# Will this change to a Trainium2 kernel pass its check?

The kernel runs 3 model parts in a row (vitl, musicgen, llama1b) on the 8 cores of one Trainium2 chip. It is written with Tile and Bass and kept as a source tree under src/, which a build step joins into one file. The check builds it, runs it in the instruction-level simulator with the race detector on, and compares the outputs with a reference. The source before the change passes.

## The change

~~~diff
--- a/src/common/vectors.py
+++ b/src/common/vectors.py
@@ -10,10 +10,8 @@
             self.at[name] = slice(n, n + src.shape[1])
             n += src.shape[1]
     def load(self, engine):
-        with self.k.section(f"{self.layer}_vectors") as s:
-            for name, src in self.spec:
-                s.sp(engine.dma_start(out=self.raw[:, self.at[name]], in_=src, allow_slow_non_contiguous=True), 16)
-            s.rest(self.raw)
+        for name, src in self.spec:
+            engine.dma_start(out=self.raw[:, self.at[name]], in_=src, allow_slow_non_contiguous=True)
     def widen(self):
         with self.k.section(f"{self.layer}_widen") as s:
             s.dve(self.k.nc.vector.tensor_copy(out=self.wide[:], in_=self.raw[:]))
--- a/src/schedule.py
+++ b/src/schedule.py
@@ -40,67 +40,53 @@
 def stages(k, v, m, l, outs):
     first, second = k.half
     x, llama = k.x, l.loads()
-    products = [vitl_mlp.products(v), *mg_prepare.products(m)]
-    v.first.load(k.nc.scalar)
-    vitl_enter.load(k, v)
-    consts.build(k)
-    k.stream.pump(v.loads(), "vitl_load")
-    vitl_enter.load_own(k, v)
-    v.vec.load(k.nc.sync)
-    m.vec.load(k.nc.sync)
-    l.vec.load(k.nc.sync)
-    k.stream.pump(m.loads(), "mg_load")
-    k.stream.pump(llama[0:2], "llama_load0")
-    consts.preload(k, F.Exp)
-    vitl_enter.norm(k, v)
-    v.first.widen()
-    vitl_enter.flip(k, v)
-    vitl_enter.heads(k, v, 0)
-    vitl_enter.heads(k, v, 1)
+    enter(k, v, m, l, llama)
     vitl_attn.rows(k, v, 0)
     vitl_attn.mix(k, v, 0)
     x.scatter_half(first)
     vitl_attn.rows(k, v, 1)
-    fold.products(k, "fold", products)
+    fold.products(k, "vitl_fold", [vitl_mlp.products(v)])
+    v.vec.widen()
+    fold.biases(k, "vitl_fold_out", [vitl_mlp.products(v)])
     vitl_own.after_attention(k, v, 0)
     x.normed(first)
-    v.vec.widen()
-    m.vec.widen()
-    fold.biases(k, "fold_out", products)
     vitl_mlp.prepare(k, v)
     vitl_attn.mix(k, v, 1)
     x.scatter_half(second)
     consts.preload(k, F.Sigmoid)
+    fold.products(k, "mg_fold", mg_prepare.products(m))
     k.stream.pump(llama[2:4], "llama_load2", behind=[first.norm])
     vitl_mlp.up(k, v, 0)
     vitl_mlp.down(k, v, 0)
     x.scatter_half(first)
     vitl_own.after_attention(k, v, 1)
     x.normed(second)
-    mg_prepare.heads(k, m)
+    m.vec.widen()
+    fold.biases(k, "mg_fold_out", mg_prepare.products(m))
     vitl_own.result(k, v, 0)
     x.normed(first)
     x.result(first, first.rows, 6)
+    mg_prepare.heads(k, m)
     vitl_mlp.up(k, v, 1)
-    vitl_mlp.down(k, v, 1)
-    x.scatter_half(second)
     consts.preload(k, F.Exp)
     k.stream.pump(llama[4:6], "llama_load4", behind=[first.norm])
     mg_attn.rows(k, m, 0)
+    vitl_mlp.down(k, v, 1)
+    x.scatter_half(second)
     mg_attn.mix(k, m, 0)
     x.scatter_half(first)
     vitl_own.result(k, v, 1)
     x.normed(second)
     x.result(second, second.rows, 6)
-    mg_prepare.source(k, m)
     mg_own.after_attention(k, m, 0)
     x.normed(first)
+    mg_prepare.source(k, m)
     mg_prepare.later(k, m)
     mg_attn.rows(k, m, 1)
+    k.stream.pump(llama[6:9], "llama_load6", behind=[first.norm])
+    mg_cross.rows(k, m, 0)
     mg_attn.mix(k, m, 1)
     x.scatter_half(second)
-    k.stream.pump(llama[6:9], "llama_load6", behind=[first.norm])
-    mg_cross.rows(k, m, 0)
     mg_cross.mix(k, m, 0)
     x.scatter_half(first)
     mg_own.after_attention(k, m, 1)
@@ -109,12 +95,11 @@
     mg_own.after_cross(k, m, 0)
     x.normed(first)
     mg_cross.rows(k, m, 1)
-    mg_cross.mix(k, m, 1)
-    x.scatter_half(second)
-    consts.preload(k, F.Gelu_apprx_tanh)
     k.stream.pump(llama[9:12], "llama_load9", behind=[first.norm])
     store(k, outs[0], 1, second.rows)
     mg_mlp.up(k, m, 0)
+    mg_cross.mix(k, m, 1)
+    x.scatter_half(second)
     mg_mlp.down(k, m, 0)
     x.scatter_half(first)
     mg_own.after_cross(k, m, 1)
@@ -123,10 +108,10 @@
     mg_own.result(k, m, 0)
     x.result(first, first.rows1, 4)
     mg_mlp.up(k, m, 1)
+    consts.preload(k, F.Silu)
+    llama_rows.flip(k, l)
     mg_mlp.down(k, m, 1)
     x.scatter_half(second)
-    consts.preload(k, F.Silu)
-    llama_rows.flip(k, l)
     llama_rows.pick(k, l)
     store(k, outs[1], 0, first.rows1)
     llama_rows.scale(k, l)
@@ -142,4 +127,21 @@
         x.gather(6 + q, l.y[q][:], l.all[:, q, :])
     for q in (0, 1):
         k.nc.sync.dma_start(out=outs[2][:, 1024 * q : 1024 * q + 1024], in_=l.all[:, q, :])
+def enter(k, v, m, l, llama):
+    v.first.load(k.nc.scalar)
+    vitl_enter.load(k, v)
+    consts.build(k)
+    k.stream.pump(v.loads(), "vitl_load")
+    v.vec.load(k.nc.scalar)
+    k.stream.pump(m.loads(), "mg_load")
+    k.stream.pump(llama[0:2], "llama_load0")
+    consts.preload(k, F.Exp)
+    vitl_enter.norm(k, v)
+    vitl_enter.load_own(k, v)
+    m.vec.load(k.nc.gpsimd)
+    l.vec.load(k.nc.gpsimd)
+    v.first.widen()
+    vitl_enter.flip(k, v)
+    vitl_enter.heads(k, v, 0)
+    vitl_enter.heads(k, v, 1)
 
--- a/src/vitl/enter.py
+++ b/src/vitl/enter.py
@@ -9,10 +9,10 @@
         k.nc.sync.dma_start(out=p.x[c][:], in_=p.ins["x"][128 * c : 128 * c + 128, :])
 def load_own(k, p):
     nc = k.nc
-    pid = nc.sync.partition_id()
+    pid = nc.gpsimd.partition_id()
     for c in range(4):
         rows = p.ins["x"][96 * c : 96 * c + 96, :]
-        nc.sync.dma_start(out=p.xown[c // 2][12 * (c % 2) : 12 * (c % 2) + 12, :], in_=rows[k.ds(pid * 12, 12), :])
+        nc.gpsimd.dma_start(out=p.xown[c // 2][12 * (c % 2) : 12 * (c % 2) + 12, :], in_=rows[k.ds(pid * 12, 12), :])
 def norm(k, p):
     nc = k.nc
     with k.section("vitl_norm") as s:
~~~

## Review

The change moves loads between queues, reorders the schedule, splits the fold and drops a section in src/common/vectors.py. What does src/schedule.py hold before the change: the plans and order around the moved calls?

~~~text
$ cat -n src/schedule.py | sed -n '1,80p'
1	import concourse.bass as bass
2	from concourse import mybir
3	from src.common import consts, fold
4	from src.common.core import Core
5	from src.common.exchange import Exchange
6	from src.common.ops import F
7	from src.common.stream import Stream
8	from src.common.work import Attn, Half
9	from src.llama1b import down as llama_down
10	from src.llama1b import gate as llama_gate
11	from src.llama1b import rows as llama_rows
12	from src.llama1b.plan import Plan as LlamaPlan
13	from src.musicgen import attn as mg_attn
14	from src.musicgen import cross as mg_cross
15	from src.musicgen import mlp as mg_mlp
16	from src.musicgen import own as mg_own
17	from src.musicgen import prepare as mg_prepare
18	from src.musicgen.plan import Plan as MgPlan
19	from src.vitl import attn as vitl_attn
20	from src.vitl import enter as vitl_enter
21	from src.vitl import mlp as vitl_mlp
22	from src.vitl import own as vitl_own
23	from src.vitl.plan import Plan as VitlPlan
24	E = mybir.EngineType
25	def store(k, out, h, rows):
26	    for t in (0, 1):
27	        at = 96 * (2 * h + t)
28	        k.nc.sync.dma_start(out=out[at : at + 96, :], in_=rows[:, t, :])
29	def run(tc, ins, outs):
30	    k = Core(tc, ins, outs)
31	    k.ds = bass.ds
32	    k.stream = Stream(k)
33	    k.half = [Half(k, h) for h in (0, 1)]
34	    k.attn = Attn(k)
35	    v, m, l = VitlPlan(k), MgPlan(k), LlamaPlan(k)
36	    k.x = Exchange(k, [t for w in k.half for t in (*w.recv, w.norm, w.rows, w.rows1)])
37	    with tc.manual_schedule(engines={E.Activation, E.DVE, E.Pool, E.SP}):
38	        stages(k, v, m, l, outs)
39	    k.x.close()
40	def stages(k, v, m, l, outs):
41	    first, second = k.half
42	    x, llama = k.x, l.loads()
43	    products = [vitl_mlp.products(v), *mg_prepare.products(m)]
44	    v.first.load(k.nc.scalar)
45	    vitl_enter.load(k, v)
46	    consts.build(k)
47	    k.stream.pump(v.loads(), "vitl_load")
48	    vitl_enter.load_own(k, v)
49	    v.vec.load(k.nc.sync)
50	    m.vec.load(k.nc.sync)
51	    l.vec.load(k.nc.sync)
52	    k.stream.pump(m.loads(), "mg_load")
53	    k.stream.pump(llama[0:2], "llama_load0")
54	    consts.preload(k, F.Exp)
55	    vitl_enter.norm(k, v)
56	    v.first.widen()
57	    vitl_enter.flip(k, v)
58	    vitl_enter.heads(k, v, 0)
59	    vitl_enter.heads(k, v, 1)
60	    vitl_attn.rows(k, v, 0)
61	    vitl_attn.mix(k, v, 0)
62	    x.scatter_half(first)
63	    vitl_attn.rows(k, v, 1)
64	    fold.products(k, "fold", products)
65	    vitl_own.after_attention(k, v, 0)
66	    x.normed(first)
67	    v.vec.widen()
68	    m.vec.widen()
69	    fold.biases(k, "fold_out", products)
70	    vitl_mlp.prepare(k, v)
71	    vitl_attn.mix(k, v, 1)
72	    x.scatter_half(second)
73	    consts.preload(k, F.Sigmoid)
74	    k.stream.pump(llama[2:4], "llama_load2", behind=[first.norm])
75	    vitl_mlp.up(k, v, 0)
76	    vitl_mlp.down(k, v, 0)
77	    x.scatter_half(first)
78	    vitl_own.after_attention(k, v, 1)
79	    x.normed(second)
80	    mg_prepare.heads(k, m)
~~~

The stages run inside manual_schedule for Activation, DVE, Pool and SP (line 37). What do section, sp, dve and rest do in src/common/core.py, the file that defines Core?

~~~text
$ cat -n src/common/core.py | sed -n '1,45p'
1	from concourse import mybir
2	from src.common.arena import Arena
3	from src.common.banks import Banks
4	ENGINES = ("pe", "act", "dve", "pool", "sp")
5	SETS = 8
6	class Count:
7	    def __init__(self, sem):
8	        self.sem, self.n = sem, 0
9	    def __call__(self, ins, by=1):
10	        ins.then_inc(self.sem, by)
11	        self.n += by
12	        return self.n
13	class Section:
14	    def __init__(self, core, name):
15	        self.core, self.name, self.done, self.others = core, name, {}, []
16	        turn = core.turn % SETS
17	        core.turn += 1
18	        self.pe, self.act, self.dve, self.pool, self.sp = (Count(s) for s in core.sets[turn])
19	    def __enter__(self):
20	        self.guard = self.core.tc.tile_critical(name=self.name, done=self.done)
21	        self.guard.__enter__()
22	        return self
23	    def ends(self, count, *tensors):
24	        self.done.setdefault((count.sem, count.n), []).extend(t[:] for t in tensors)
25	    def rest(self, *tensors):
26	        self.others += [t[:] for t in tensors]
27	    def __exit__(self, *exc):
28	        for count in (self.pe, self.act, self.dve, self.pool, self.sp):
29	            if count.n:
30	                self.done.setdefault((count.sem, count.n), []).extend(self.others)
31	        return self.guard.__exit__(*exc)
32	class Core:
33	    FOLD_BANK = 3
34	    def __init__(self, tc, ins, outs):
35	        self.tc, self.nc, self.ins, self.outs = tc, tc.nc, ins, outs
36	        self.arena, self.banks = Arena(tc.nc), Banks(tc.nc)
37	        self.sets = [[tc.alloc_semaphore(f"s{i}_{e}") for e in ENGINES] for i in range(SETS)]
38	        self.turn = 0
39	    def section(self, name):
40	        return Section(self, name)
41	    def tensors_of(self, *views, but=()):
42	        found = {v.tensor.name: v.tensor for v in (x[:] for x in views)}
43	        for t in but:
44	            found.pop(t[:].tensor.name, None)
45	        return list(found.values())
~~~

Section takes one of 8 semaphore sets by turn (core.py lines 4-18 and 37). What do fold.products and fold.biases in src/common/fold.py keep between them, and in which bank, now that the fold is split in two?

~~~text
$ cat -n src/common/fold.py | sed -n '1,32p'
1	from src.common.ops import A, group
2	def products(k, name, parts):
3	    nc, bank = k.nc, k.banks[k.FOLD_BANK]
4	    with k.section(name) as s:
5	        col = 0
6	        for weights, vec, bias, out, more in parts:
7	            for w in weights:
8	                for m in range(w.shape[2] // 128):
9	                    group(k, s, bank[:, col : col + 1], [(w[:, j, 128 * m : 128 * m + 128], vec.bf16(bias)[:, j : j + 1]) for j in range(8)])
10	                    col += 1
11	            s.rest(*weights, vec.raw)
12	        s.rest(bank)
13	def biases(k, name, parts):
14	    nc, bank, col = k.nc, k.banks[k.FOLD_BANK], 0
15	    with k.section(name) as s:
16	        for weights, vec, bias, out, more in parts:
17	            src = bank[:, col : col + out.shape[1]]
18	            col += out.shape[1]
19	            if more is None:
20	                s.dve(nc.vector.tensor_copy(out=out[:], in_=src))
21	            else:
22	                s.dve(nc.vector.tensor_tensor(out=out[:], in0=src, in1=vec[more], op=A.add))
23	                s.rest(vec.wide)
24	            s.ends(s.dve, out)
25	        s.rest(bank)
26	def scale(k, name, weights, vec, gain):
27	    with k.section(name) as s:
28	        for w in weights:
29	            for j in range(8):
30	                s.dve(k.nc.vector.tensor_scalar(out=w[:, j, :], in0=w[:, j, :], scalar1=vec[gain][:, j : j + 1], scalar2=None, op0=A.mult))
31	            s.ends(s.dve, w)
32	        s.rest(vec.wide)
~~~

core.py line 33 and fold.py line 3 put the fold products in bank 3, read back by biases from column 0. What do src/common/banks.py indices and groups name, and which half holds bank 3?

~~~text
$ cat -n src/common/banks.py | sed -n '1,12p'
1	from src.common.ops import BF16, F32
2	class Banks:
3	    def __init__(self, nc):
4	        self.t = [nc.alloc_psum_tensor(f"bank{i}", [128, 512], F32) for i in range(8)]
5	    def of(self, half, tile, i):
6	        return self.t[4 * half + 2 * tile + i]
7	    def half(self, half):
8	        return self.t[4 * half : 4 * half + 4]
9	    def __getitem__(self, i):
10	        return self.t[i]
11	def b16(bank):
12	    return bank[:].bitcast(BF16)
~~~

What tiles does src/common/work.py give to each half and share through Attn, now that attention of one half crosses other stages?

~~~text
$ cat -n src/common/work.py | sed -n '1,28p'
1	from src.common.norm import Moments
2	from src.common.ops import BF16, F32, HALF, OWN, TILE
3	class Half:
4	    def __init__(self, k, h):
5	        place, self.h = k.arena.place, h
6	        tiles = lambda region, name: [place(region, f"{name}{2 * h + t}", [TILE, 1024], BF16, at=(2 * h + t) * 2048) for t in (0, 1)]
7	        self.send, self.recv = tiles("send", "send"), tiles("recv", "recv")
8	        self.rows = place("vitl_rows", f"vitl_rows{h}", [TILE, 2, 1024], BF16)
9	        self.rows1 = place("mg_rows", f"mg_rows{h}", [TILE, 2, 1024], BF16)
10	        self.norm = place("norm", f"norm{h}", [TILE, 2, 1024], BF16)
11	        self.hT = place("hT", f"hT{h}", [128, 8, HALF], BF16)
12	        self.qT = place("heads", f"qT{h}", [128, HALF], BF16)
13	        self.kT = place("heads", f"kT{h}", [128, HALF], BF16)
14	        self.v = place("heads", f"v{h}", [TILE, 2, 128], BF16)
15	        self.mixT = place("heads", f"mixT{h}", [128, HALF], BF16)
16	        self.hidT = place("hid", f"hidT{h}", [128, 4, HALF], BF16)
17	        self.yn = place("send", f"yn{h}", [OWN, 1024], BF16, at=4096 * h)
18	        self.top = place("own", f"top{h}", [OWN, 1024], BF16)
19	        self.low = place("own", f"low{h}", [OWN, 1024], BF16)
20	        self.moments = Moments(k, "const", f"m{h}")
21	class Attn:
22	    def __init__(self, k):
23	        place = k.arena.place
24	        self.probs = [place("probs", f"probs{t}", [TILE, 2, 384], BF16) for t in (0, 1)]
25	        self.flipT = [place("flipT", f"flipT{t}", [128, 768], BF16) for t in (0, 1)]
26	        self.peak, self.total, self.inv = ([place("const", f"{n}{t}", [TILE, 2], F32) for t in (0, 1)] for n in ("peak", "total", "inv"))
27	    def rows(self):
28	        return *self.probs, *self.peak, *self.total, *self.inv
~~~

What do products, prepare, up and down of src/vitl/mlp.py read and write, and in which banks?

~~~text
$ cat -n src/vitl/mlp.py | sed -n '1,37p'
1	from src.common.flip import flip_half
2	from src.common import fold
3	from src.common.mlp import down_half, up_half
4	from src.common.ops import A, F
5	from src.vitl.config import GATE
6	def products(p):
7	    return [p.up], p.vec, "b_m", p.bup, "bup"
8	def prepare(k, p):
9	    with k.section("vitl_gate_bias") as s:
10	        s.dve(k.nc.vector.tensor_scalar(out=p.bgate[:], in0=p.bup[:], scalar1=GATE, scalar2=None, op0=A.mult))
11	        s.rest(p.bup, p.bgate)
12	    fold.scale(k, "vitl_scale", [p.up], p.vec, "g_m")
13	def up(k, p, h):
14	    w, nc, freed = k.half[h], k.nc, {}
15	    with k.section(f"vitl_up{h}") as s:
16	        d, a = flip_half(k, s, w)
17	        nc.tensor.wait_ge(s.dve.sem, d)
18	        nc.tensor.wait_ge(s.act.sem, a)
19	        def act(s, w, m, bank):
20	            gate = p.gate[m % 2]
21	            nc.scalar.wait_ge(s.pe.sem, s.pe.n)
22	            if m >= 2:
23	                nc.scalar.wait_ge(s.dve.sem, freed[m - 2])
24	            n = s.act(nc.scalar.activation(out=gate[:], in_=bank, func=F.Sigmoid, bias=p.bgate[:, m : m + 1], scale=GATE))
25	            if m % 2:
26	                nc.vector.wait_ge(s.act.sem, n)
27	                for i in (m - 1, m):
28	                    src = k.banks.of(w.h, m // 2, 1)[:, 192 * (i % 2) : 192 * (i % 2) + 192]
29	                    freed[i] = s.dve(nc.vector.scalar_tensor_tensor(out=w.hidT[:, i, :], in0=src, scalar=p.bup[:, i : i + 1], in1=p.gate[i % 2][:], op0=A.add, op1=A.mult))
30	        up_half(k, s, w, p.up, act)
31	        s.ends(s.dve, w.hidT)
32	        s.rest(w.norm, w.hT, p.up, p.bgate, p.bup, *p.gate, k.consts.ident, *k.banks.half(h))
33	def down(k, p, h):
34	    w = k.half[h]
35	    with k.section(f"vitl_down{h}") as s:
36	        down_half(k, s, w, p.down)
37	        s.rest(w.hidT, p.down, *k.banks.half(h))
~~~

What do products, heads, source and later of src/musicgen/prepare.py need, and what do they overwrite?

~~~text
$ cat -n src/musicgen/prepare.py | sed -n '1,26p'
1	from src.common.banks import b16
2	from src.common import fold
3	from src.common.ops import F, group
4	def source(k, p):
5	    nc, bank = k.nc, k.banks[k.FOLD_BANK]
6	    with k.section("mg_source") as s:
7	        b = b16(bank)
8	        for j in range(6):
9	            n = s.pe(nc.tensor.transpose(b[:, 128 * j : 128 * j + 128], p.mem[:, j::6], k.consts.ident[:]))
10	        nc.scalar.wait_ge(s.pe.sem, n)
11	        n = s.act(nc.scalar.activation(out=p.memT[:].rearrange("p j t -> p (j t)"), in_=b[:, 0:768], func=F.Copy))
12	        nc.tensor.wait_ge(s.act.sem, n)
13	        group(k, s, bank[:, 0:128], [(p.ck[:, j, :], p.memT[:, j, :]) for j in range(6)])
14	        n = group(k, s, bank[:, 128:256], [(p.memT[:, j, :], p.cv[:, j, :]) for j in range(6)])
15	        nc.vector.wait_ge(s.pe.sem, n)
16	        s.dve(nc.vector.tensor_copy(out=p.kT[:], in_=bank[:, 0:128]))
17	        s.dve(nc.vector.tensor_copy(out=p.v[:], in_=bank[:, 128:256]))
18	        s.dve(nc.vector.memset(p.zero[:], 0.0))
19	        s.rest(p.mem, p.memT, p.ck, p.cv, p.kT, p.v, p.zero, k.consts.ident, bank)
20	def products(p):
21	    return [([p.wq, p.wk, p.wv], p.vec, "b_a", p.bias, None), ([p.cq], p.vec, "b_c", p.cbias, None), ([p.up], p.vec, "b_m", p.ubias, None)]
22	def heads(k, p):
23	    fold.scale(k, "mg_scale_a", [p.wq, p.wk, p.wv], p.vec, "g_a")
24	def later(k, p):
25	    fold.scale(k, "mg_scale_c", [p.cq], p.vec, "g_c")
26	    fold.scale(k, "mg_scale_m", [p.up], p.vec, "g_m")
~~~

The fold bank is bank 3, banks.half(0) is banks 0 to 3, and vitl_mlp.up(0) reads banks.of(0,1,1), which is bank 3. Attn has one set of probs for both halves. What does src/common/mlp.py write in these banks?

~~~text
$ cat -n src/common/mlp.py | sed -n '1,13p'
1	from src.common.mix import send_tile
2	from src.common.ops import group, tile
3	def up_half(k, s, w, weight, act):
4	    for pair in (0, 1):
5	        bank = k.banks.of(w.h, pair, 1)
6	        for i in (0, 1):
7	            m = 2 * pair + i
8	            group(k, s, bank[:, 192 * i : 192 * i + 192], [(weight[:, j, 128 * m : 128 * m + 128], w.hT[:, j, :]) for j in range(8)])
9	        for i in (0, 1):
10	            act(s, w, 2 * pair + i, bank[:, 192 * i : 192 * i + 192])
11	def down_half(k, s, w, weight):
12	    for t in (0, 1):
13	        send_tile(k, s, w, t, [(w.hidT[:, m, tile(t)], weight[:, m, :]) for m in range(4)])
~~~

Which probs columns does mg_cross.rows(0) write in src/musicgen/cross.py, through the shared Attn tiles?

~~~text
$ cat -n src/musicgen/cross.py | sed -n '1,20p'
1	from src.common.flip import flip_half
2	from src.common.mix import mix_half
3	from src.common.project import q_and_k
4	from src.common.softmax import softmax_half
5	from src.musicgen.config import SOURCE
6	def rows(k, p, h):
7	    w, nc = k.half[h], k.nc
8	    with k.section(f"mg_cross_rows{h}") as s:
9	        d, a = flip_half(k, s, w)
10	        nc.tensor.wait_ge(s.dve.sem, d)
11	        nc.tensor.wait_ge(s.act.sem, a)
12	        q_and_k(k, s, w, lambda j: w.hT[:, j, :], p.cq, None, p.cbias[:], None)
13	        nc.tensor.wait_ge(s.dve.sem, s.dve.n)
14	        softmax_half(k, s, w, lambda t: [(p.kT, SOURCE)])
15	        s.rest(w.norm, w.hT, w.qT, p.cq, p.cbias, p.kT, *k.attn.rows(), k.consts.ident, *k.banks.half(h))
16	def mix(k, p, h):
17	    w = k.half[h]
18	    with k.section(f"mg_cross_mix{h}") as s:
19	        mix_half(k, s, w, lambda t: [(p.v, SOURCE)], p.co, p.zero[:])
20	        s.rest(*k.attn.probs, *k.attn.flipT, p.v, w.mixT, p.co, p.zero, k.consts.ident, *k.banks.half(h))
~~~

Which probs does src/musicgen/attn.py mix(1) read after mg_cross.rows(0), and does it keep them anywhere else?

~~~text
$ cat -n src/musicgen/attn.py | sed -n '1,23p'
1	from src.common.flip import flip_half
2	from src.common.mix import mix_half
3	from src.common.project import q_and_k, values
4	from src.common.softmax import softmax_half
5	def rows(k, p, h):
6	    w, nc = k.half[h], k.nc
7	    with k.section(f"mg_heads{h}") as s:
8	        d, a = flip_half(k, s, w)
9	        nc.tensor.wait_ge(s.dve.sem, d)
10	        nc.tensor.wait_ge(s.act.sem, a)
11	        hT = lambda j: w.hT[:, j, :]
12	        q_and_k(k, s, w, hT, p.wq, p.wk, p.bias[:, 0:1], p.bias[:, 1:2])
13	        values(k, s, w, hT, p.wv)
14	        s.rest(w.norm, w.hT, w.qT, w.kT, w.v, p.wq, p.wk, p.wv, p.bias, k.consts.ident, *k.banks.half(h))
15	    with k.section(f"mg_rows{h}") as s:
16	        before = [(k.half[0].kT, 192)] if h else []
17	        softmax_half(k, s, w, lambda t: before + [(w.kT, 96 * t + 96)], causal=True)
18	        s.rest(w.qT, w.kT, *([k.half[0].kT] if h else []), *k.attn.rows(), k.consts.ident, k.consts.mask, *k.banks.half(h))
19	def mix(k, p, h):
20	    w = k.half[h]
21	    with k.section(f"mg_mix{h}") as s:
22	        mix_half(k, s, w, lambda t: [(k.half[c // 2].v[:, c % 2, :], 96) for c in range(2 * h + t + 1)], p.wo, p.bias[:, 2:3])
23	        s.rest(*k.attn.probs, *k.attn.flipT, *(k.half[i].v for i in range(h + 1)), w.mixT, p.wo, p.bias, k.consts.ident, *k.banks.half(h))
~~~

In src/common/softmax.py, where do the probabilities go?

~~~text
$ cat -n src/common/softmax.py | sed -n '1,36p'
1	from src.common.ops import A, F, TILE, X, tile
2	def scores(k, s, w, t, keys, causal):
3	    nc = k.nc
4	    for head in (0, 1):
5	        bank, r, at = k.banks.of(w.h, t, head), slice(64 * head, 64 * head + 64), 0
6	        for kT, n in keys:
7	            last = at + n == sum(n for _, n in keys)
8	            ins = nc.tensor.matmul(bank[0:TILE, at : at + n], lhsT=w.qT[r, tile(t)], rhs=kT[r, 0:n], start=at == 0, stop=last and not causal)
9	            at += n
10	        if causal:
11	            ins = nc.tensor.matmul(bank[0:TILE, at - TILE : at], lhsT=k.consts.ident[0:TILE, 0:TILE], rhs=k.consts.mask[:], start=False, stop=True)
12	        s.pe(ins)
13	    return at
14	def softmax_half(k, s, w, keys, causal=False):
15	    nc, b = k.nc, k.attn
16	    width, peak, exp = {}, {}, {}
17	    for t in (0, 1):
18	        width[t] = scores(k, s, w, t, keys(t), causal)
19	        scored = s.pe.n
20	        for head in (0, 1):
21	            nc.vector.wait_ge(s.pe.sem, scored - 1 + head)
22	            peak[t, head] = s.dve(nc.vector.tensor_reduce(out=b.peak[t][:, head : head + 1], in_=k.banks.of(w.h, t, head)[0:TILE, 0 : width[t]],
23	                                                          axis=X, op=A.max, negate=True))
24	    for t in (0, 1):
25	        for head in (0, 1):
26	            nc.scalar.wait_ge(s.dve.sem, peak[t, head])
27	            exp[t] = s.act(nc.scalar.activation(out=b.probs[t][:, head, 0 : width[t]], in_=k.banks.of(w.h, t, head)[0:TILE, 0 : width[t]], func=F.Exp,
28	                                                bias=b.peak[t][:, head : head + 1], scale=1.0, accum_out=b.total[t][:, head : head + 1]))
29	    for t in (0, 1):
30	        nc.vector.wait_ge(s.act.sem, exp[t])
31	        r = s.dve(nc.vector.reciprocal(out=b.inv[t][:], in_=b.total[t][:]))
32	        nc.vector.wait_ge(s.dve.sem, r)
33	        for head in (0, 1):
34	            p = b.probs[t][:, head, 0 : width[t]]
35	            s.dve(nc.vector.tensor_scalar(out=p, in0=p, scalar1=b.inv[t][:, head : head + 1], scalar2=None, op0=A.mult))
36	        s.ends(s.dve, b.probs[t])
~~~

up_half writes banks.of(h, pair, 1), which is bank 3 for half 0, pair 1; softmax_half writes one shared probs per tile. In src/common/mix.py, how does mix_half read probs, flipT and the banks, so that the effect of a crossed rows call on mix can be worked out?

~~~text
$ cat -n src/common/mix.py | sed -n '1,47p'
1	from src.common.banks import b16
2	from src.common.ops import A, F, LEFT, RIGHT, TILE, tile
3	def mix_half(k, s, w, values, wo, bias):
4	    nc, b = k.nc, k.attn
5	    flipped, mixed = {}, {}
6	    for t in (0, 1):
7	        flipped[t] = flip_rows(k, s, w, t, values(t))
8	    for t in (0, 1):
9	        (nc.tensor).wait_ge(*flipped[t])
10	        bank, vs = k.banks.of(w.h, t, 1), values(t)
11	        for head in (0, 1):
12	            r = slice(64 * head, 64 * head + 64)
13	            for i, (v, n) in enumerate(vs):
14	                col = (head * len(vs) + i) * TILE
15	                ins = nc.tensor.matmul(bank[r, 0:TILE], lhsT=v[0:n, r], rhs=b.flipT[t][0:n, col : col + TILE], start=i == 0, stop=i == len(vs) - 1)
16	        m = s.pe(ins)
17	        nc.vector.wait_ge(s.pe.sem, m)
18	        mixed[t] = s.dve(nc.vector.tensor_scalar(out=w.mixT[:, tile(t)], in0=bank[:, 0:TILE], scalar1=bias, scalar2=None, op0=A.add))
19	    for t in (0, 1):
20	        nc.tensor.wait_ge(s.dve.sem, mixed[t])
21	        send_tile(k, s, w, t, [(w.mixT[:, tile(t)], wo[:])])
22	def flip_rows(k, s, w, t, vs):
23	    nc, b = k.nc, k.attn
24	    bank, n = b16(k.banks.of(w.h, t, 0)), vs[0][1]
25	    for head in (0, 1):
26	        for i in range(len(vs)):
27	            col = (head * len(vs) + i) * TILE
28	            ins = nc.tensor.transpose(bank[0:n, col : col + TILE], b.probs[t][:, head, n * i : n * i + n], k.consts.ident[0:TILE, 0:TILE])
29	    p, cols = s.pe(ins), 2 * len(vs) * TILE
30	    if t == 0:
31	        nc.scalar.wait_ge(s.pe.sem, p)
32	        return s.act.sem, s.act(nc.scalar.activation(out=b.flipT[t][0:n, 0:cols], in_=bank[0:n, 0:cols], func=F.Copy))
33	    nc.vector.wait_ge(s.pe.sem, p)
34	    return s.dve.sem, s.dve(nc.vector.tensor_copy(out=b.flipT[t][0:n, 0:cols], in_=bank[0:n, 0:cols]))
35	def send_tile(k, s, w, t, pairs):
36	    nc = k.nc
37	    left, right = k.banks.of(w.h, t, 0), k.banks.of(w.h, t, 1)
38	    for bank, cols in ((left, LEFT), (right, RIGHT)):
39	        for i, (lhsT, rhs) in enumerate(pairs):
40	            ins = nc.tensor.matmul(bank[0:TILE, :], lhsT=lhsT, rhs=rhs[:, cols], start=i == 0, stop=i == len(pairs) - 1)
41	        n = s.pe(ins)
42	    nc.scalar.wait_ge(s.pe.sem, n - 1)
43	    s.act(nc.scalar.activation(out=w.send[t][:, LEFT], in_=left[0:TILE, :], func=F.Copy))
44	    nc.vector.wait_ge(s.pe.sem, n)
45	    s.dve(nc.vector.tensor_copy(out=w.send[t][:, RIGHT], in_=right[0:TILE, :]))
46	    s.ends(s.act, w.send[t])
47	    s.ends(s.dve, w.send[t])
~~~

mix_half reads, through flip_rows, the columns of probs that its values call for. Does the check report wrong values, given the two overwrites on bank 3 and probs?

## Verdict

1. The change splits the fold, crosses attention stages, and moves loads.
2. Bank 3: core.py 33 and fold.py 3 put the mg products there, and biases reads it back from column 0. Between mg_fold and mg_fold_out now stand vitl_mlp.up(0) and down(0). up_half writes banks.of(0,1,1), which is 0+2+1 = bank 3 (banks.py 6, mlp.py 5-8), and send_tile writes its rows 0:TILE, all columns, for t=1 (mix.py 37-40). m.bias, cbias and ubias therefore take down-projection sums in these rows and what up_half left in the others.
3. Shared probs: work.py 24 has one pair. mg_cross.rows(0) now follows mg_attn.rows(1) and precedes mg_attn.mix(1), so softmax.py 27 overwrites the leading probs columns that mix.py 28 reads. mg_cross.mix(0) then reads the leftover cross probs, which stay intact.
4. Steps 2 and 3 weigh most: finite but wrong numbers.

Forecast: wrong values.

## The check

~~~text
tile_stack_vitl_musicgen_llama1b.py: 37 modules, 1124 lines
Relative error of output 0 in the simulator: 3.859e-03
Relative error of output 1 in the simulator: 8.256e-01
Relative error of output 2 in the simulator: 7.805e-01
E   AssertionError: relative error 8.255711e-01 > 2e-2 in output 1
E   assert 0.8255710884049942 < 0.02
1 failed
~~~

## Finding the cause

The check answered: relative error 8.256e-01 in output 1 and 7.805e-01 in output 2, while output 0 stays at 3.859e-03, so wrong values hold. At which lines of the changed src/schedule.py do the fold, the biases and the crossed rows and mix calls stand?

~~~text
$ cat -n src/schedule.py | sed -n '40,118p'
40	def stages(k, v, m, l, outs):
41	    first, second = k.half
42	    x, llama = k.x, l.loads()
43	    enter(k, v, m, l, llama)
44	    vitl_attn.rows(k, v, 0)
45	    vitl_attn.mix(k, v, 0)
46	    x.scatter_half(first)
47	    vitl_attn.rows(k, v, 1)
48	    fold.products(k, "vitl_fold", [vitl_mlp.products(v)])
49	    v.vec.widen()
50	    fold.biases(k, "vitl_fold_out", [vitl_mlp.products(v)])
51	    vitl_own.after_attention(k, v, 0)
52	    x.normed(first)
53	    vitl_mlp.prepare(k, v)
54	    vitl_attn.mix(k, v, 1)
55	    x.scatter_half(second)
56	    consts.preload(k, F.Sigmoid)
57	    fold.products(k, "mg_fold", mg_prepare.products(m))
58	    k.stream.pump(llama[2:4], "llama_load2", behind=[first.norm])
59	    vitl_mlp.up(k, v, 0)
60	    vitl_mlp.down(k, v, 0)
61	    x.scatter_half(first)
62	    vitl_own.after_attention(k, v, 1)
63	    x.normed(second)
64	    m.vec.widen()
65	    fold.biases(k, "mg_fold_out", mg_prepare.products(m))
66	    vitl_own.result(k, v, 0)
67	    x.normed(first)
68	    x.result(first, first.rows, 6)
69	    mg_prepare.heads(k, m)
70	    vitl_mlp.up(k, v, 1)
71	    consts.preload(k, F.Exp)
72	    k.stream.pump(llama[4:6], "llama_load4", behind=[first.norm])
73	    mg_attn.rows(k, m, 0)
74	    vitl_mlp.down(k, v, 1)
75	    x.scatter_half(second)
76	    mg_attn.mix(k, m, 0)
77	    x.scatter_half(first)
78	    vitl_own.result(k, v, 1)
79	    x.normed(second)
80	    x.result(second, second.rows, 6)
81	    mg_own.after_attention(k, m, 0)
82	    x.normed(first)
83	    mg_prepare.source(k, m)
84	    mg_prepare.later(k, m)
85	    mg_attn.rows(k, m, 1)
86	    k.stream.pump(llama[6:9], "llama_load6", behind=[first.norm])
87	    mg_cross.rows(k, m, 0)
88	    mg_attn.mix(k, m, 1)
89	    x.scatter_half(second)
90	    mg_cross.mix(k, m, 0)
91	    x.scatter_half(first)
92	    mg_own.after_attention(k, m, 1)
93	    x.normed(second)
94	    store(k, outs[0], 0, first.rows)
95	    mg_own.after_cross(k, m, 0)
96	    x.normed(first)
97	    mg_cross.rows(k, m, 1)
98	    k.stream.pump(llama[9:12], "llama_load9", behind=[first.norm])
99	    store(k, outs[0], 1, second.rows)
100	    mg_mlp.up(k, m, 0)
101	    mg_cross.mix(k, m, 1)
102	    x.scatter_half(second)
103	    mg_mlp.down(k, m, 0)
104	    x.scatter_half(first)
105	    mg_own.after_cross(k, m, 1)
106	    x.normed(second)
107	    l.vec.widen()
108	    mg_own.result(k, m, 0)
109	    x.result(first, first.rows1, 4)
110	    mg_mlp.up(k, m, 1)
111	    consts.preload(k, F.Silu)
112	    llama_rows.flip(k, l)
113	    mg_mlp.down(k, m, 1)
114	    x.scatter_half(second)
115	    llama_rows.pick(k, l)
116	    store(k, outs[1], 0, first.rows1)
117	    llama_rows.scale(k, l)
118	    llama_gate.gate(k, l)
~~~

The listing shows mg_fold at line 57, mg_fold_out at line 65, mg_cross.rows(0) at line 87 and mg_attn.mix(1) at line 88. Do the outputs match once both producers stand where no other writer of bank 3 or probs comes before their readers?

The check names relative error 8.256e-01 in output 1; output 2 is off by 7.805e-01. Two changed orders in src/schedule.py overwrite contents before they are read. First, mg_fold (line 57) leaves its sums in bank 3, then vitl_mlp.up(0) and down(0) (lines 59-60) write bank 3 through banks.of(0,1,1), and mg_fold_out (line 65) copies those numbers into the musicgen biases. Second, mg_attn.rows(1) (line 85) fills the single pair of probs, mg_cross.rows(0) (line 87) overwrites their leading columns, and mg_attn.mix(1) (line 88) multiplies the values by these partly overwritten probs. The early places of mg_fold and mg_cross.rows(0) set the faults off.

~~~diff
--- a/src/schedule.py
+++ b/src/schedule.py
@@ -54,13 +54,13 @@
     vitl_attn.mix(k, v, 1)
     x.scatter_half(second)
     consts.preload(k, F.Sigmoid)
-    fold.products(k, "mg_fold", mg_prepare.products(m))
     k.stream.pump(llama[2:4], "llama_load2", behind=[first.norm])
     vitl_mlp.up(k, v, 0)
     vitl_mlp.down(k, v, 0)
     x.scatter_half(first)
     vitl_own.after_attention(k, v, 1)
     x.normed(second)
+    fold.products(k, "mg_fold", mg_prepare.products(m))
     m.vec.widen()
     fold.biases(k, "mg_fold_out", mg_prepare.products(m))
     vitl_own.result(k, v, 0)
@@ -84,9 +84,9 @@
     mg_prepare.later(k, m)
     mg_attn.rows(k, m, 1)
     k.stream.pump(llama[6:9], "llama_load6", behind=[first.norm])
-    mg_cross.rows(k, m, 0)
     mg_attn.mix(k, m, 1)
     x.scatter_half(second)
+    mg_cross.rows(k, m, 0)
     mg_cross.mix(k, m, 0)
     x.scatter_half(first)
     mg_own.after_attention(k, m, 1)
~~~

The check will likely pass: output 0 stays near 3.859e-03, and outputs 1 and 2 fall below 2e-2, because between mg_fold and mg_fold_out only m.vec.widen remains, and each rows call is followed by its own mix before the next rows call.

~~~text
tile_stack_vitl_musicgen_llama1b.py: 37 modules, 1124 lines
Relative error of output 0 in the simulator: 3.859e-03
Relative error of output 1 in the simulator: 5.936e-03
Relative error of output 2 in the simulator: 6.979e-03
1 passed
~~~

The fix was run again with one part left out at a time (lines of the changed kernel):
- src/schedule.py:57: not needed, the check passes without it.
- src/schedule.py:64: needed; without it: E   AssertionError: relative error 7.783437e-01 > 2e-2 in output 1
- src/schedule.py:87: needed; without it: E   AssertionError: relative error 2.969309e-01 > 2e-2 in output 1
- src/schedule.py:90: needed; without it: E   concourse.bass_interp.WorkerRaceCondition: Worker process crashed during simulation: 1 (exit code 1), 2 (exit code 1), 3 (exit code 1), 4 (exit code 1), 5 (exit code 1), 6 (exit code 1), 7 (exit c

What is left of the fix, which passes:

~~~diff
--- a/src/schedule.py
+++ b/src/schedule.py
@@ -61,6 +61,7 @@
     x.scatter_half(first)
     vitl_own.after_attention(k, v, 1)
     x.normed(second)
+    fold.products(k, "mg_fold", mg_prepare.products(m))
     m.vec.widen()
     fold.biases(k, "mg_fold_out", mg_prepare.products(m))
     vitl_own.result(k, v, 0)
@@ -84,9 +85,9 @@
     mg_prepare.later(k, m)
     mg_attn.rows(k, m, 1)
     k.stream.pump(llama[6:9], "llama_load6", behind=[first.norm])
-    mg_cross.rows(k, m, 0)
     mg_attn.mix(k, m, 1)
     x.scatter_half(second)
+    mg_cross.rows(k, m, 0)
     mg_cross.mix(k, m, 0)
     x.scatter_half(first)
     mg_own.after_attention(k, m, 1)
~~~

## Why

Two reorderings in src/schedule.py let contents be overwritten before their reader. mg_fold leaves sums in bank 3; vitl_mlp.up(0) and down(0) write that bank before mg_fold_out copies it into the musicgen biases. mg_attn.rows(1) fills the shared probs; mg_cross.rows(0) overwrites leading columns before mg_attn.mix(1) reads them. With the early mg_cross.rows(0) left in, output 1 missed by 2.969e-01, which bears out the probs fault. The run without line 64 had no mg_fold at all, so the bank 3 overwrite is not isolated.

The check passed where the last fold of the musicgen sums reached its biases copy with no other writer of bank 3 between, mg_attn.rows(1) reached mg_attn.mix(1) with no other writer of probs between, and mg_cross.rows(0) still stood before mg_cross.mix(0); it failed with both crossed, and with the probs alone crossed.

Read before the verdict: src/schedule.py:1-80, src/common/core.py:1-45, src/common/fold.py:1-32, src/common/banks.py:1-12, src/common/work.py:1-28, src/vitl/mlp.py:1-37, src/musicgen/prepare.py:1-26, src/common/mlp.py:1-13, src/musicgen/cross.py:1-20, src/musicgen/attn.py:1-23, src/common/softmax.py:1-36, src/common/mix.py:1-47.
